# Will this change to a Trainium2 kernel pass its check?

The kernel runs 3 model parts in a row (amd135, samvit, qwen05) on the 8 cores of one Trainium2 chip. It is written with Tile and Bass and kept as a source tree under src/, which a build step joins into one file. The check builds it, runs it in the instruction-level simulator with the race detector on, and compares the outputs with a reference. The source before the change passes.

## The change

~~~diff
--- a/src/amd135/feed.py
+++ b/src/amd135/feed.py
@@ -1,5 +1,5 @@
 from src.common import attention, mlp, norm, outproj, stream
-from src.common.mlp import DOWN, EXPAND
+from src.common.mlp import DOWN, EXPAND, FLIP
 from src.amd135.config import EPS, GAIN_M, PIECES, WIDTH
 def pe(k, w, loads):
     s, sb = k.s, k.sb
@@ -9,7 +9,7 @@
     outproj.join(k, w["o"], (4, 5), None)
     for i in range(2):
         k.nc.tensor.wait_ge(s.summed, i + 1)
-        norm.flip_blocks(k, sb.xn, i, 2 + i)
+        norm.flip_blocks(k, sb.xn, i, FLIP[i])
     def both(n):
         for i, signal in enumerate((s.gate_done, s.up_done)):
             stream.arrived(k, w, 4 + 3 * n + i, loads)
@@ -33,7 +33,7 @@
     nc, s, sb = k.nc, k.s, k.sb
     outproj.mix_operand(k, nc.scalar.copy, nc.scalar.wait_ge, 0)
     outproj.mix_operand(k, nc.scalar.copy, nc.scalar.wait_ge, 1)
-    nc.scalar.wait_ge(s.summed, 2)
+    nc.scalar.wait_ge(s.widened, 2)
     norm.square(k, sb.x[:], sb.hid[:].rearrange("p a f -> p (a f)")[:, 0:768], st)
     nc.scalar.wait_ge(s.scaled, 1)
     for n in range(PIECES):
@@ -43,17 +43,16 @@
     mlp.hid_out(k, PIECES - 1)
 def dve(k, st, gain, last):
     nc, s, sb = k.nc, k.s, k.sb
+    outproj.add_residual(k, sb.xn, (0, 1), s.joined, 1, s.summed)
     for i in range(2):
-        nc.vector.wait_ge(s.joined, i + 1)
-        outproj.residual(k, i, i, s.summed, sb.xn)
-    for i in range(2):
-        norm.gain_blocks(k, sb.hT2, gain, i, 2 + i)
+        norm.gain_blocks(k, sb.hT2, gain, i, FLIP[i])
+    outproj.add_residual(k, sb.x, (0, 1), s.joined, 1, s.widened)
     nc.vector.wait_ge(s.scaled, 1)
     for n in range(PIECES):
         mlp.gate_times_up(k, n, st[:, 4:5])
-    for i, bank in enumerate(DOWN):
-        nc.vector.wait_ge(s.down_done, 2 * (PIECES - 1) + i + 1)
-        outproj.residual(k, bank, i, s.summed_f, sb.xb, not last)
+    outproj.add_residual(k, sb.xb, DOWN, s.down_done, 2 * PIECES - 1, s.next_in)
+    if not last:
+        outproj.add_residual(k, sb.x, DOWN, s.down_done, 2 * PIECES - 1, s.next_x)
 def run(k, layer, w, loads, last):
     s, sb, bank = k.s, k.sb, k.whole
     st, gain = sb.stats_m, sb.gains[:, GAIN_M[layer] : GAIN_M[layer] + 6]
@@ -61,7 +60,7 @@
         (s.mix_flipped, 2): [sb.mixF[:], sb.mixH[:]],
         (s.mix_ready, 2): [],
         (s.joined, 2): [sb.mixT[:], w["o"][:]],
-        (s.summed, 2): [], (s.cleared, 1): [sb.kq[:]],
+        (s.summed, 2): [], (s.widened, 2): [], (s.cleared, 1): [sb.kq[:]],
         (s.squared, 1): [], (s.scaled, 1): [sb.minus_half[:]], (s.pool_step, 3): [],
         (s.flipped, 2): [sb.xn[:]],
         (s.operand, 2): [sb.gains[:]],
@@ -72,8 +71,10 @@
         (s.hid_flipped, PIECES): [sb.hid[:], sb.tables[:]],
         (s.hid_ready, PIECES): [bank[4], bank[5]],
         (s.down_done, 2 * PIECES): [w[6 + 3 * n][:] for n in range(PIECES)] + [sb.hidT[:]],
-        (s.summed_f, 2): [sb.x[:], sb.xb[:], bank[6], bank[7]],
+        (s.next_in, 2): [sb.x[:], sb.xb[:], bank[6], bank[7]],
     }
+    if not last:
+        done[(s.next_x, 2)] = [sb.x[:], bank[6], bank[7]]
     with k.tc.tile_critical(name=f"amd{layer}_feed", done=done):
         pe(k, w, loads)
         act(k, st)
--- a/src/common/mlp.py
+++ b/src/common/mlp.py
@@ -1,7 +1,9 @@
 from src.common.kinds import ACT, BF, OP
-EXPAND, FLIP, DOWN = ((0, 1), (2, 3)), (4, 5), (6, 7)
+EXPAND, FLIP, DOWN = ((2, 3), (0, 1)), (4, 5), (6, 7)
 def expand(k, n, w, bank, signal, first_waits, row=None):
     nc, sb, s = k.nc, k.sb, k.s
+    if n == 1:
+        nc.tensor.wait_ge(s.widened, 2)
     if n >= 2:
         nc.tensor.wait_ge(s.hid_done, n - 1)
     for b in range(6):
--- a/src/common/outproj.py
+++ b/src/common/outproj.py
@@ -33,13 +33,10 @@
                 p, at = row
                 last = nc.tensor.matmul(out, lhsT=sb.ones[p : p + 1, :], rhs=sb.rows[p : p + 1, at + c.start : at + c.stop], start=False, stop=True)
             last.then_inc(s.joined, 1)
-def residual(k, bank, i, signal, narrow=None, wide=True):
+def add_residual(k, out, banks, ready, first, signal):
     nc, x = k.nc, k.sb.x
-    c = slice(384 * i, 384 * i + 384)
-    ps = k.banks[bank][:, 0:384]
-    if narrow is not None:
-        last = nc.vector.tensor_tensor(narrow[:, c], ps, x[:, c], OP.add)
-    if wide:
-        last = nc.vector.tensor_tensor(x[:, c], ps, x[:, c], OP.add)
-    last.then_inc(signal, 1)
+    for i, bank in enumerate(banks):
+        c = slice(384 * i, 384 * i + 384)
+        nc.vector.wait_ge(ready, first + i)
+        nc.vector.tensor_tensor(out[:, c], k.banks[bank][:, 0:384], x[:, c], OP.add).then_inc(signal, 1)
 
--- a/src/common/signals.py
+++ b/src/common/signals.py
@@ -3,7 +3,7 @@
     "squared scaled pool_step flipped operand "
     "projected evacuated turn_step turned split heads_out values_out "
     "scored maxed rowed row_copied spread raised mixed inverted normed cleared "
-    "mix_flipped mix_ready joined summed summed_f gate_done up_done bent bent_twice hid_done hid_flipped hid_ready down_done "
+    "mix_flipped mix_ready joined summed widened next_in next_x gate_done up_done bent bent_twice hid_done hid_flipped hid_ready down_done "
     "down_step centered aggregated"
 ).split()
 RING = 16
--- a/src/samvit/feed.py
+++ b/src/samvit/feed.py
@@ -10,7 +10,7 @@
     outproj.join(k, w["o"], (4, 5), ROWS["o"])
     for i in range(2):
         k.nc.tensor.wait_ge(s.centered, i + 1)
-        norm.flip_blocks(k, sb.xn, i, 2 + i)
+        norm.flip_blocks(k, sb.xn, i, FLIP[i])
     def up(n):
         stream.arrived(k, w, 4 + 2 * n, loads)
         mlp.expand(k, n, w[4 + 2 * n], EXPAND[n % 2][0], s.up_done, n == 0, ROW_UP[n])
@@ -41,21 +41,17 @@
         nc.scalar.activation(sb.hid[:, n % 2, :], k.banks[EXPAND[n % 2][0]], ACT.Gelu_apprx_tanh).then_inc(s.hid_done, 1)
 def dve(k, st, gain, bias):
     nc, s, sb = k.nc, k.s, k.sb
-    for i in range(2):
-        nc.vector.wait_ge(s.joined, i + 1)
-        outproj.residual(k, i, i, s.summed)
-    nc.vector.wait_ge(s.summed, 2)
+    outproj.add_residual(k, sb.x, (0, 1), s.joined, 1, s.widened)
+    nc.vector.wait_ge(s.widened, 2)
     norm.moments(k, sb.x, st)
     norm.center(k, sb.x, sb.xn, st)
     for i in range(2):
-        norm.gain_bias_blocks(k, sb.hT2, gain, bias, i, 2 + i)
+        norm.gain_bias_blocks(k, sb.hT2, gain, bias, i, FLIP[i])
     for n in range(PIECES):
         nc.vector.wait_ge(s.hid_flipped, n + 1)
         ps = k.banks[FLIP[n % 2]][:, 0:256].bitcast(BF)
         nc.vector.tensor_copy(sb.hidT[:, n % 3].rearrange("p b t -> p (b t)"), ps).then_inc(s.hid_ready, 1)
-    for i, bank in enumerate(DOWN):
-        nc.vector.wait_ge(s.down_done, 2 * (PIECES - 1) + i + 1)
-        outproj.residual(k, bank, i, s.summed_f, sb.xb, False)
+    outproj.add_residual(k, sb.xb, DOWN, s.down_done, 2 * PIECES - 1, s.next_in)
 def run(k, w, loads):
     s, sb, bank = k.s, k.sb, k.whole
     st = sb.stats_m
@@ -64,7 +60,7 @@
         (s.mix_flipped, 2): [sb.mixF[:], sb.mixH[:]],
         (s.mix_ready, 2): [],
         (s.joined, 2): [sb.mixT[:], w["o"][:]],
-        (s.summed, 2): [],
+        (s.widened, 2): [],
         (s.aggregated, 2): [], (s.squared, 1): [], (s.scaled, 1): [sb.minus_half[:]], (s.pool_step, 1): [],
         (s.centered, 2): [st[:]],
         (s.flipped, 2): [sb.xn[:]],
@@ -74,7 +70,7 @@
         (s.hid_flipped, PIECES): [sb.hid[:], sb.tables[:]],
         (s.hid_ready, PIECES): [bank[4], bank[5]],
         (s.down_done, 2 * PIECES): [w[5 + 2 * n][:] for n in range(PIECES)] + [sb.hidT[:], sb.rows[:], sb.ones[:]],
-        (s.summed_f, 2): [sb.x[:], sb.xb[:], bank[6], bank[7]],
+        (s.next_in, 2): [sb.x[:], sb.xb[:], bank[6], bank[7]],
     }
     with k.tc.tile_critical(name="sam_feed", done=done):
         stream.refill(k, loads, done)
~~~

## Review

The change rewrites the residual sums, the bank order EXPAND and the semaphore names. Which engine orders, waits and done entries does src/amd135/feed.py hold before the change?

~~~text
$ cat -n src/amd135/feed.py | sed -n '1,80p'
1	from src.common import attention, mlp, norm, outproj, stream
2	from src.common.mlp import DOWN, EXPAND
3	from src.amd135.config import EPS, GAIN_M, PIECES, WIDTH
4	def pe(k, w, loads):
5	    s, sb = k.s, k.sb
6	    outproj.flip_full(k)
7	    outproj.join(k, w["o"], (0, 1, 2, 3))
8	    outproj.flip_half(k)
9	    outproj.join(k, w["o"], (4, 5), None)
10	    for i in range(2):
11	        k.nc.tensor.wait_ge(s.summed, i + 1)
12	        norm.flip_blocks(k, sb.xn, i, 2 + i)
13	    def both(n):
14	        for i, signal in enumerate((s.gate_done, s.up_done)):
15	            stream.arrived(k, w, 4 + 3 * n + i, loads)
16	            mlp.expand(k, n, w[4 + 3 * n + i], EXPAND[n % 2][i], signal, n == 0 and i == 0)
17	    def down(n):
18	        stream.arrived(k, w, 6 + 3 * n, loads)
19	        mlp.contract(k, n, w[6 + 3 * n], n == PIECES - 1)
20	    both(0)
21	    both(1)
22	    mlp.flip_hid(k, 0)
23	    both(2)
24	    down(0)
25	    mlp.flip_hid(k, 1)
26	    both(3)
27	    mlp.flip_hid(k, 2)
28	    down(1)
29	    down(2)
30	    mlp.flip_hid(k, 3)
31	    down(3)
32	def act(k, st):
33	    nc, s, sb = k.nc, k.s, k.sb
34	    outproj.mix_operand(k, nc.scalar.copy, nc.scalar.wait_ge, 0)
35	    outproj.mix_operand(k, nc.scalar.copy, nc.scalar.wait_ge, 1)
36	    nc.scalar.wait_ge(s.summed, 2)
37	    norm.square(k, sb.x[:], sb.hid[:].rearrange("p a f -> p (a f)")[:, 0:768], st)
38	    nc.scalar.wait_ge(s.scaled, 1)
39	    for n in range(PIECES):
40	        mlp.bend_gate(k, n, st[:, 3:4])
41	        if n:
42	            mlp.hid_out(k, n - 1)
43	    mlp.hid_out(k, PIECES - 1)
44	def dve(k, st, gain, last):
45	    nc, s, sb = k.nc, k.s, k.sb
46	    for i in range(2):
47	        nc.vector.wait_ge(s.joined, i + 1)
48	        outproj.residual(k, i, i, s.summed, sb.xn)
49	    for i in range(2):
50	        norm.gain_blocks(k, sb.hT2, gain, i, 2 + i)
51	    nc.vector.wait_ge(s.scaled, 1)
52	    for n in range(PIECES):
53	        mlp.gate_times_up(k, n, st[:, 4:5])
54	    for i, bank in enumerate(DOWN):
55	        nc.vector.wait_ge(s.down_done, 2 * (PIECES - 1) + i + 1)
56	        outproj.residual(k, bank, i, s.summed_f, sb.xb, not last)
57	def run(k, layer, w, loads, last):
58	    s, sb, bank = k.s, k.sb, k.whole
59	    st, gain = sb.stats_m, sb.gains[:, GAIN_M[layer] : GAIN_M[layer] + 6]
60	    done = {
61	        (s.mix_flipped, 2): [sb.mixF[:], sb.mixH[:]],
62	        (s.mix_ready, 2): [],
63	        (s.joined, 2): [sb.mixT[:], w["o"][:]],
64	        (s.summed, 2): [], (s.cleared, 1): [sb.kq[:]],
65	        (s.squared, 1): [], (s.scaled, 1): [sb.minus_half[:]], (s.pool_step, 3): [],
66	        (s.flipped, 2): [sb.xn[:]],
67	        (s.operand, 2): [sb.gains[:]],
68	        (s.gate_done, PIECES): [w[4 + 3 * n][:] for n in range(PIECES)],
69	        (s.up_done, PIECES): [w[5 + 3 * n][:] for n in range(PIECES)] + [sb.hT2[:]],
70	        (s.bent, PIECES): [], (s.bent_twice, PIECES): [],
71	        (s.hid_done, PIECES): [sb.gated[:], st[:], bank[0], bank[2]],
72	        (s.hid_flipped, PIECES): [sb.hid[:], sb.tables[:]],
73	        (s.hid_ready, PIECES): [bank[4], bank[5]],
74	        (s.down_done, 2 * PIECES): [w[6 + 3 * n][:] for n in range(PIECES)] + [sb.hidT[:]],
75	        (s.summed_f, 2): [sb.x[:], sb.xb[:], bank[6], bank[7]],
76	    }
77	    with k.tc.tile_critical(name=f"amd{layer}_feed", done=done):
78	        pe(k, w, loads)
79	        act(k, st)
80	        norm.scale(k, st, WIDTH, EPS, True)
~~~

The file and the removed residual in the change show that summed used to come after both sums of a half, that hid_done releases bank[0] and bank[2], and that summed_f releases x, xb, bank[6] and bank[7]. What do expand, flip_hid, contract and the gate functions wait for in src/common/mlp.py?

~~~text
$ cat -n src/common/mlp.py | sed -n '1,80p'
1	from src.common.kinds import ACT, BF, OP
2	EXPAND, FLIP, DOWN = ((0, 1), (2, 3)), (4, 5), (6, 7)
3	def expand(k, n, w, bank, signal, first_waits, row=None):
4	    nc, sb, s = k.nc, k.sb, k.s
5	    if n >= 2:
6	        nc.tensor.wait_ge(s.hid_done, n - 1)
7	    for b in range(6):
8	        if first_waits and b in (0, 3):
9	            nc.tensor.wait_ge(s.operand, 1 + b // 3)
10	        last = nc.tensor.matmul(k.banks[bank], lhsT=sb.hT2[:, b, :], rhs=w[:, b, :], start=b == 0, stop=b == 5 and row is None)
11	    if row is not None:
12	        p, c = row
13	        last = nc.tensor.matmul(k.banks[bank], lhsT=sb.ones[p : p + 1, :], rhs=sb.rows[p : p + 1, c : c + 512], start=False, stop=True)
14	    last.then_inc(signal, 1)
15	def flip_hid(k, n):
16	    nc, sb, s = k.nc, k.sb, k.s
17	    nc.tensor.wait_ge(s.hid_done, n + 1)
18	    if n >= 2:
19	        nc.tensor.wait_ge(s.hid_ready, n - 1)
20	    ps = k.banks[FLIP[n % 2]][:, 0:256].bitcast(BF)
21	    for b in range(4):
22	        last = nc.tensor.transpose(ps[:, b * 128 : b * 128 + 128], sb.hid[:, n % 2, b * 128 : b * 128 + 128], sb.ident)
23	    last.then_inc(s.hid_flipped, 1)
24	def contract(k, n, w, last_piece, row=None):
25	    nc, sb, s = k.nc, k.sb, k.s
26	    nc.tensor.wait_ge(s.hid_ready, n + 1)
27	    for i, bank in enumerate(DOWN):
28	        c = slice(i * 384, i * 384 + 384)
29	        for b in range(4):
30	            last = nc.tensor.matmul(
31	                k.banks[bank][:, 0:384], lhsT=sb.hidT[:, n % 3, b, :], rhs=w[:, b, c],
32	                start=n == 0 and b == 0, stop=last_piece and b == 3 and row is None,
33	            )
34	        if last_piece and row is not None:
35	            p, at = row
36	            last = nc.tensor.matmul(k.banks[bank][:, 0:384], lhsT=sb.ones[p : p + 1, :], rhs=sb.rows[p : p + 1, at + c.start : at + c.stop], start=False, stop=True)
37	        last.then_inc(s.down_done, 1)
38	def bend_gate(k, n, half_scale):
39	    nc, sb, s = k.nc, k.sb, k.s
40	    nc.scalar.wait_ge(s.gate_done, n + 1)
41	    if n >= 2:
42	        nc.scalar.wait_ge(s.hid_done, n - 1)
43	    nc.scalar.activation(sb.gated[:, n % 2, :], k.banks[EXPAND[n % 2][0]], ACT.Tanh, scale=half_scale).then_inc(s.bent, 1)
44	def hid_out(k, n):
45	    nc, sb, s = k.nc, k.sb, k.s
46	    nc.scalar.wait_ge(s.hid_flipped, n + 1)
47	    ps = k.banks[FLIP[n % 2]][:, 0:256].bitcast(BF)
48	    nc.scalar.copy(sb.hidT[:, n % 3].rearrange("p b t -> p (b t)"), ps).then_inc(s.hid_ready, 1)
49	def gate_times_up(k, n, half_square):
50	    nc, sb, s = k.nc, k.sb, k.s
51	    g, u = (k.banks[b] for b in EXPAND[n % 2])
52	    t = sb.gated[:, n % 2, :]
53	    nc.vector.wait_ge(s.bent, n + 1)
54	    nc.vector.scalar_tensor_tensor(t, t, 1.0, g, OP.add, OP.mult).then_inc(s.bent_twice, 1)
55	    nc.vector.wait_ge(s.bent_twice, n + 1)
56	    nc.vector.wait_ge(s.up_done, n + 1)
57	    if n >= 2:
58	        nc.vector.wait_ge(s.hid_flipped, n - 1)
59	    nc.vector.scalar_tensor_tensor(sb.hid[:, n % 2, :], t, half_square, u, OP.mult, OP.mult).then_inc(s.hid_done, 1)
~~~

The change splits the two sums of a half into xn and x. Which waits and counts do join, the flips and residual hold in src/common/outproj.py?

~~~text
$ cat -n src/common/outproj.py | sed -n '1,50p'
1	from src.common.kinds import BF, OP
2	def flip_full(k):
3	    nc, sb, s = k.nc, k.sb, k.s
4	    ps = k.banks[2][:, 0:256].bitcast(BF)
5	    flat = sb.mixF[:].rearrange("p r f -> p (r f)")
6	    for b in range(4):
7	        last = nc.tensor.transpose(ps[:, b * 128 : b * 128 + 128], flat[:, b * 128 : b * 128 + 128], sb.ident)
8	    last.then_inc(s.mix_flipped, 1)
9	def flip_half(k):
10	    nc, sb, s = k.nc, k.sb, k.s
11	    ps = k.banks[3][:, 0:128].bitcast(BF)
12	    for r in range(8):
13	        j, p = r // 2, r % 2
14	        rows, c = slice(64 * (j % 2), 64 * (j % 2) + 64), 128 * (j // 2) + 64 * p
15	        last = nc.tensor.transpose(ps[rows, c : c + 64], sb.mixH[:, r, :], sb.ident[0:64, 0:64])
16	    last.then_inc(s.mix_flipped, 1)
17	def mix_operand(k, copy, wait, part):
18	    sb, s = k.sb, k.s
19	    wait(s.mix_flipped, part + 1)
20	    lo, hi = ((0, 4), (4, 6))[part]
21	    ps = k.banks[2 + part][:, 0 : 64 * (hi - lo)].bitcast(BF)
22	    copy(sb.mixT[:, lo:hi, :].rearrange("p b t -> p (b t)"), ps).then_inc(s.mix_ready, 1)
23	def join(k, w, blocks, row=None):
24	    nc, sb, s = k.nc, k.sb, k.s
25	    nc.tensor.wait_ge(s.mix_ready, 1 if blocks[0] == 0 else 2)
26	    for n in range(2):
27	        c = slice(n * 384, n * 384 + 384)
28	        out = k.banks[n][:, 0:384]
29	        for b in blocks:
30	            last = nc.tensor.matmul(out, lhsT=sb.mixT[:, b, :], rhs=w[:, b, c], start=b == 0, stop=b == 5 and row is None)
31	        if blocks[-1] == 5:
32	            if row is not None:
33	                p, at = row
34	                last = nc.tensor.matmul(out, lhsT=sb.ones[p : p + 1, :], rhs=sb.rows[p : p + 1, at + c.start : at + c.stop], start=False, stop=True)
35	            last.then_inc(s.joined, 1)
36	def residual(k, bank, i, signal, narrow=None, wide=True):
37	    nc, x = k.nc, k.sb.x
38	    c = slice(384 * i, 384 * i + 384)
39	    ps = k.banks[bank][:, 0:384]
40	    if narrow is not None:
41	        last = nc.vector.tensor_tensor(narrow[:, c], ps, x[:, c], OP.add)
42	    if wide:
43	        last = nc.vector.tensor_tensor(x[:, c], ps, x[:, c], OP.add)
44	    last.then_inc(signal, 1)
~~~

src/amd135/feed.py and the change show that norm.flip_blocks and norm.gain_blocks took banks 2 and 3 and now take banks 4 and 5. What do these functions, square and scale wait for and signal in src/common/norm.py?

~~~text
$ cat -n src/common/norm.py | sed -n '1,80p'
1	from src.common.kinds import ACT, BF, OP
2	def square(k, x, junk, st):
3	    k.nc.scalar.activation(junk, x, ACT.Square, accum_out=st[:, 0:1]).then_inc(k.s.squared, 1)
4	def scale(k, st, width, eps, halves):
5	    nc, s, n = k.nc, k.s, st.shape[0]
6	    nc.gpsimd.wait_ge(s.squared, 1)
7	    nc.gpsimd.tensor_scalar(st[:, 1:2], st[:, 0:1], 1.0 / width, eps, OP.mult, OP.add).then_inc(s.pool_step, 1)
8	    nc.gpsimd.wait_ge(s.pool_step, 1)
9	    last = nc.gpsimd.tensor_tensor(st[:, 2:3], st[:, 1:2], k.sb.minus_half[0:n], OP.pow)
10	    if halves:
11	        last.then_inc(s.pool_step, 1)
12	        nc.gpsimd.wait_ge(s.pool_step, 2)
13	        nc.gpsimd.tensor_scalar(st[:, 3:4], st[:, 2:3], 0.5, None, OP.mult).then_inc(s.pool_step, 1)
14	        nc.gpsimd.wait_ge(s.pool_step, 3)
15	        last = nc.gpsimd.tensor_tensor(st[:, 4:5], st[:, 3:4], st[:, 2:3], OP.mult)
16	    last.then_inc(s.scaled, 1)
17	def flip_blocks(k, x, i, bank):
18	    ps = k.banks[bank].bitcast(BF)
19	    for b in range(3):
20	        c = (3 * i + b) * 128
21	        last = k.nc.tensor.transpose(ps[:, b * 128 : b * 128 + 128], x[:, c : c + 128], k.sb.ident)
22	    last.then_inc(k.s.flipped, 1)
23	def gain_blocks(k, hT, gain, i, bank):
24	    nc, s = k.nc, k.s
25	    nc.vector.wait_ge(s.flipped, i + 1)
26	    ps = k.banks[bank][:, 0:192].bitcast(BF).rearrange("p (b t) -> p b t", b=3)
27	    g = gain[:, 3 * i : 3 * i + 3].unsqueeze(2).to_broadcast([128, 3, 128])
28	    nc.vector.tensor_tensor(hT[:, 3 * i : 3 * i + 3, :], ps, g, OP.mult).then_inc(s.operand, 1)
29	def moments(k, x, st):
30	    nc, s = k.nc, k.s
31	    for i in range(2):
32	        nc.vector.bn_stats(st[:, 6 * i : 6 * i + 6], x[:, 384 * i : 384 * i + 384]).then_inc(s.aggregated, 1)
33	    nc.vector.wait_ge(s.aggregated, 2)
34	    nc.vector.bn_aggr(st[:, 12:14], st[:, 0:12]).then_inc(s.squared, 1)
35	def deviation_scale(k, st, eps):
36	    nc, s = k.nc, k.s
37	    nc.gpsimd.wait_ge(s.squared, 1)
38	    nc.gpsimd.tensor_scalar(st[:, 14:15], st[:, 13:14], eps, None, OP.add).then_inc(s.pool_step, 1)
39	    nc.gpsimd.wait_ge(s.pool_step, 1)
40	    nc.gpsimd.tensor_tensor(st[:, 15:16], st[:, 14:15], k.sb.minus_half[:], OP.pow).then_inc(s.scaled, 1)
41	def center(k, x, xn, st):
42	    nc, s = k.nc, k.s
43	    nc.vector.wait_ge(s.scaled, 1)
44	    for i in range(2):
45	        c = slice(384 * i, 384 * i + 384)
46	        nc.vector.tensor_scalar(xn[:, c], x[:, c], st[:, 12:13], st[:, 15:16], OP.subtract, OP.mult).then_inc(s.centered, 1)
47	def gain_bias_blocks(k, hT, gain, bias, i, bank):
48	    nc, s = k.nc, k.s
49	    nc.vector.wait_ge(s.flipped, i + 1)
50	    ps = k.banks[bank][:, 0:192].bitcast(BF)
51	    for b in range(3):
52	        n = 3 * i + b
53	        last = nc.vector.tensor_scalar(hT[:, n, :], ps[:, b * 128 : b * 128 + 128], gain[:, n : n + 1], bias[:, n : n + 1], OP.mult, OP.add)
54	    last.then_inc(s.operand, 1)
~~~

The change shows the amd135 side, whose done dictionary gains widened and next_in, and next_x when not last. What order and done entries does src/samvit/feed.py hold before the change?

~~~text
$ cat -n src/samvit/feed.py | sed -n '1,80p'
1	from src.common import mlp, norm, outproj, stream
2	from src.common.kinds import ACT, BF
3	from src.common.mlp import DOWN, EXPAND, FLIP
4	from src.samvit.config import BIAS_M, EPS, GAIN_M, PIECES, ROW_UP, ROWS
5	def pe(k, w, loads):
6	    s, sb = k.s, k.sb
7	    outproj.flip_full(k)
8	    outproj.join(k, w["o"], (0, 1, 2, 3))
9	    outproj.flip_half(k)
10	    outproj.join(k, w["o"], (4, 5), ROWS["o"])
11	    for i in range(2):
12	        k.nc.tensor.wait_ge(s.centered, i + 1)
13	        norm.flip_blocks(k, sb.xn, i, 2 + i)
14	    def up(n):
15	        stream.arrived(k, w, 4 + 2 * n, loads)
16	        mlp.expand(k, n, w[4 + 2 * n], EXPAND[n % 2][0], s.up_done, n == 0, ROW_UP[n])
17	    def down(n):
18	        stream.arrived(k, w, 5 + 2 * n, loads)
19	        mlp.contract(k, n, w[5 + 2 * n], n == PIECES - 1, ROWS["down"])
20	    up(0)
21	    up(1)
22	    for n in range(3):
23	        mlp.flip_hid(k, n)
24	        up(n + 2)
25	        down(n)
26	    mlp.flip_hid(k, 3)
27	    up(5)
28	    mlp.flip_hid(k, 4)
29	    down(3)
30	    down(4)
31	    mlp.flip_hid(k, 5)
32	    down(5)
33	def act(k):
34	    nc, s, sb = k.nc, k.s, k.sb
35	    outproj.mix_operand(k, nc.scalar.copy, nc.scalar.wait_ge, 0)
36	    outproj.mix_operand(k, nc.scalar.copy, nc.scalar.wait_ge, 1)
37	    for n in range(PIECES):
38	        nc.scalar.wait_ge(s.up_done, n + 1)
39	        if n >= 2:
40	            nc.scalar.wait_ge(s.hid_flipped, n - 1)
41	        nc.scalar.activation(sb.hid[:, n % 2, :], k.banks[EXPAND[n % 2][0]], ACT.Gelu_apprx_tanh).then_inc(s.hid_done, 1)
42	def dve(k, st, gain, bias):
43	    nc, s, sb = k.nc, k.s, k.sb
44	    for i in range(2):
45	        nc.vector.wait_ge(s.joined, i + 1)
46	        outproj.residual(k, i, i, s.summed)
47	    nc.vector.wait_ge(s.summed, 2)
48	    norm.moments(k, sb.x, st)
49	    norm.center(k, sb.x, sb.xn, st)
50	    for i in range(2):
51	        norm.gain_bias_blocks(k, sb.hT2, gain, bias, i, 2 + i)
52	    for n in range(PIECES):
53	        nc.vector.wait_ge(s.hid_flipped, n + 1)
54	        ps = k.banks[FLIP[n % 2]][:, 0:256].bitcast(BF)
55	        nc.vector.tensor_copy(sb.hidT[:, n % 3].rearrange("p b t -> p (b t)"), ps).then_inc(s.hid_ready, 1)
56	    for i, bank in enumerate(DOWN):
57	        nc.vector.wait_ge(s.down_done, 2 * (PIECES - 1) + i + 1)
58	        outproj.residual(k, bank, i, s.summed_f, sb.xb, False)
59	def run(k, w, loads):
60	    s, sb, bank = k.s, k.sb, k.whole
61	    st = sb.stats_m
62	    gain, bias = (sb.gains[:, c : c + 6] for c in (GAIN_M, BIAS_M))
63	    done = {
64	        (s.mix_flipped, 2): [sb.mixF[:], sb.mixH[:]],
65	        (s.mix_ready, 2): [],
66	        (s.joined, 2): [sb.mixT[:], w["o"][:]],
67	        (s.summed, 2): [],
68	        (s.aggregated, 2): [], (s.squared, 1): [], (s.scaled, 1): [sb.minus_half[:]], (s.pool_step, 1): [],
69	        (s.centered, 2): [st[:]],
70	        (s.flipped, 2): [sb.xn[:]],
71	        (s.operand, 2): [sb.gains[:]],
72	        (s.up_done, PIECES): [w[4 + 2 * n][:] for n in range(PIECES)] + [sb.hT2[:]],
73	        (s.hid_done, PIECES): [bank[0], bank[2]],
74	        (s.hid_flipped, PIECES): [sb.hid[:], sb.tables[:]],
75	        (s.hid_ready, PIECES): [bank[4], bank[5]],
76	        (s.down_done, 2 * PIECES): [w[5 + 2 * n][:] for n in range(PIECES)] + [sb.hidT[:], sb.rows[:], sb.ones[:]],
77	        (s.summed_f, 2): [sb.x[:], sb.xb[:], bank[6], bank[7]],
78	    }
79	    with k.tc.tile_critical(name="sam_feed", done=done):
80	        stream.refill(k, loads, done)
~~~

src/amd135/feed.py shows done passed to tile_critical with sb.x under two signals after the change, when not last. Where do src/ and its sections use tile_critical, the bank list whole, and semaphore clears?

~~~text
$ grep -rnE 'tile_critical|whole|banks\b.*=|sem_clear|clear|open_signals' src
src/qwen05/layer.py:43:            nc.tensor.matmul(k.banks[bank][0:TOKENS, 0:n], lhsT=q.t_hT[:, b, :], rhs=q.qkv[:, b, c : c + n], start=b == 0, stop=False)
src/qwen05/layer.py:44:        nc.tensor.matmul(k.banks[bank][0:TOKENS, 0:n], lhsT=sb.ones[0:1, 0:TOKENS], rhs=sb.qwen_rows[0:1, c : c + n], start=False, stop=True)
src/qwen05/layer.py:64:    nc.tensor.matmul(k.banks[1][:, 0:2], lhsT=q.t_qk[:, 896:1024], rhs=sb.own_cols[:], start=True, stop=True)
src/qwen05/layer.py:66:        nc.tensor.matmul(k.banks[2][0:1, 128 * b : 128 * b + 128], lhsT=sb.own_cols[:, b : b + 1], rhs=q.t_v[:], start=True, stop=True)
src/qwen05/layer.py:79:            nc.tensor.matmul(k.banks[n][rows, :], lhsT=q.t_q_blocks[:, b, :], rhs=sb.cacheT[:, b, 512 * n : 512 * n + 512], start=True, stop=True)
src/qwen05/layer.py:80:        nc.tensor.matmul(k.banks[4][rows, 0:1], lhsT=q.t_q_blocks[:, b, :], rhs=q.t_new_kT[:, b : b + 1], start=True, stop=True)
src/qwen05/layer.py:82:        nc.vector.tensor_reduce(st[:, 4 + i : 5 + i], k.whole[2 * i][0:64], FREE, OP.max)
src/qwen05/layer.py:87:        nc.scalar.activation(q.t_probs[:, 1024 * i : 1024 * i + 1024], k.whole[2 * i][0:64], ACT.Exp, bias=st[:, 7:8], scale=0.125, accum_out=st[:, 8 + i : 9 + i])
src/qwen05/layer.py:88:    nc.scalar.activation(st[:, 10:11], k.banks[4][0:64, 0:1], ACT.Exp, bias=st[:, 7:8], scale=0.125)
src/qwen05/layer.py:96:    nc.tensor.matmul(k.banks[4][0:1, 0:64], lhsT=q.t_new_p[:], rhs=sb.ident[0:64, 0:64], start=True, stop=True)
src/qwen05/layer.py:101:            nc.tensor.matmul(k.banks[6][rows, 0:128], lhsT=q.t_probsT[:, t, rows], rhs=q.past_v[:, b, :, t, :], start=t == 0, stop=False)
src/qwen05/layer.py:102:        nc.tensor.matmul(k.banks[6][rows, 0:128], lhsT=q.t_new_pT[0:1, rows], rhs=q.t_new_v[0:1, b, :], start=False, stop=True)
src/qwen05/layer.py:133:                nc.tensor.matmul(k.banks[bank][:, 16 * f : 16 * f + 16], lhsT=w[:, b, 128 * f : 128 * f + 128], rhs=q.t_hT[:, b, :], start=b == 0, stop=b == BLOCKS - 1)
src/qwen05/layer.py:154:        nc.tensor.matmul(k.banks[i][0:TOKENS, 0:448], lhsT=sb.sum_cores[:], rhs=q.t_parts[:, c], start=True, stop=True)
src/samvit/feed.py:60:    s, sb, bank = k.s, k.sb, k.whole
src/samvit/feed.py:79:    with k.tc.tile_critical(name="sam_feed", done=done):
src/samvit/loads.py:3:from src.common.stream import Piece, head_rows, rows_of, whole
src/samvit/loads.py:8:        w[n] = Piece(k, f"sam_{n}", i, [128, 6, 768], [(whole, rows_of(ins[f"samvit_w_{n}"][:, :]))])
src/samvit/loads.py:12:        w[4 + 2 * n] = Piece(k, f"sam_up{n}", 4 + 2 * n, [128, 6, 512], [(whole, rows_of(ins["samvit_w_up"][:, c]))])
src/samvit/loads.py:13:        w[5 + 2 * n] = Piece(k, f"sam_down{n}", 5 + 2 * n, [128, 4, 768], [(whole, rows_of(ins["samvit_w_down"][c, :]))])
src/samvit/attend.py:29:    with k.tc.tile_critical(name="sam_attend", done=done):
src/samvit/heads.py:13:    with k.tc.tile_critical(name="sam_heads", done=done):
src/schedule.py:6:from src.common.signals import open_signals
src/schedule.py:58:    k = SimpleNamespace(tc=tc, nc=nc, ins=ins, outs=outs, arena=arena, sb=arena.sb, banks=arena.banks, whole=arena.whole, s=open_signals(tc))
src/common/norm.py:26:    ps = k.banks[bank][:, 0:192].bitcast(BF).rearrange("p (b t) -> p b t", b=3)
src/common/arena.py:77:    banks = [t[:, c : c + 512] for t in twos for c in (0, 512)] + [t[:] for t in ones]
src/common/arena.py:78:    whole = [t[:] for t in twos for _ in range(2)] + [t[:] for t in ones]
src/common/arena.py:79:    return SimpleNamespace(base=base, total=total, start=start, sb=put, banks=banks, whole=whole)
src/common/stream.py:12:def whole(t):
src/common/stream.py:22:    with k.tc.tile_critical(name=name, done=done):
src/common/mlp.py:10:        last = nc.tensor.matmul(k.banks[bank], lhsT=sb.hT2[:, b, :], rhs=w[:, b, :], start=b == 0, stop=b == 5 and row is None)
src/common/mlp.py:13:        last = nc.tensor.matmul(k.banks[bank], lhsT=sb.ones[p : p + 1, :], rhs=sb.rows[p : p + 1, c : c + 512], start=False, stop=True)
src/common/mlp.py:31:                k.banks[bank][:, 0:384], lhsT=sb.hidT[:, n % 3, b, :], rhs=w[:, b, c],
src/common/mlp.py:36:            last = nc.tensor.matmul(k.banks[bank][:, 0:384], lhsT=sb.ones[p : p + 1, :], rhs=sb.rows[p : p + 1, at + c.start : at + c.stop], start=False, stop=True)
src/common/mlp.py:43:    nc.scalar.activation(sb.gated[:, n % 2, :], k.banks[EXPAND[n % 2][0]], ACT.Tanh, scale=half_scale).then_inc(s.bent, 1)
src/common/signals.py:5:    "scored maxed rowed row_copied spread raised mixed inverted normed cleared "
src/common/signals.py:10:def open_signals(tc):
src/common/attention.py:30:    scores = k.whole[PAIRS[i % 2][0]][:, 0 : columns(tile)]
src/common/attention.py:39:        last = nc.tensor.matmul(k.banks[ROW_BANKS[c]][64:65, 128 * n : 128 * n + 128], lhsT=sb.negmax[:, i : i + 1], rhs=sb.ident, start=True, stop=True)
src/common/attention.py:62:    nc.scalar.activation(sb.probs[:, j % PROBS, t.lo : t.hi], k.banks[KEY_BANKS[j % 2]][:, t.lo : t.hi], ACT.Exp, scale=0.125).then_inc(s.raised, 1)
(55 lines in all)
~~~

src/amd135/feed.py shows that done maps a pair of semaphore and count to a list of tiles. Do the pages under docs/ describe tile_critical and done, so that a tile in two entries can be judged?

~~~text
$ grep -rnE 'tile_critical|done=|alloc_semaphore' docs
(library or docs, not printed)
~~~

02-tile.md, line 147, treats a tile that stands under several keys of done as finished once each of them is reached. What do the page's lines on done say for x under next_in and next_x?

~~~text
$ cat -n docs/trainium-docs/programming-models/02-tile.md | sed -n '116,180p'
(library or docs, not printed)
~~~

The page lines on done are the key rule for x under next_in and next_x. The grep shows that src/schedule.py opens the signals and builds k. In which order does it run the sections?

~~~text
$ cat -n src/schedule.py | sed -n '1,80p'
1	from types import SimpleNamespace
2	from concourse import mybir
3	from src.common import attention, consts, exchange, stream
4	from src.common.arena import open_arena
5	from src.common.kinds import OP
6	from src.common.signals import open_signals
7	from src.amd135 import attend as amd_attend
8	from src.amd135 import config as amd_config
9	from src.amd135 import feed as amd_feed
10	from src.amd135 import heads as amd_heads
11	from src.amd135 import loads as amd_loads
12	from src.samvit import attend as sam_attend
13	from src.samvit import config as sam_config
14	from src.samvit import feed as sam_feed
15	from src.samvit import heads as sam_heads
16	from src.samvit import loads as sam_loads
17	from src.qwen05 import layer as qwen
18	from src.qwen05 import load as qwen_load
19	from src.qwen05.plan import open_plan
20	IN_ORDER = {mybir.EngineType.PE, mybir.EngineType.Activation, mybir.EngineType.SP, mybir.EngineType.Pool}
21	def gains_late(ins):
22	    sam = [(ins[f"samvit_{n}"][:], at - 24) for n, at in (("g_a", sam_config.GAIN_A), ("b_a", sam_config.BIAS_A), ("g_m", sam_config.GAIN_M), ("b_m", sam_config.BIAS_M))]
23	    return sam + [(ins["qwen05_g_a"][:], qwen.GAIN_A - 24), (ins["qwen05_g_m"][:], qwen.GAIN_M - 24)]
24	def prologue(k):
25	    nc, sb, ins = k.nc, k.sb, k.ins
26	    nc.scalar.dma_start(out=sb.xb[:], in_=ins["amd135_x"][:, :])
27	    consts.load_gains(k, sb.gains_raw, nc.scalar, [(ins["amd135_g_a"][:, :], 0), (ins["amd135_g_m"][:, :], 12)])
28	    consts.load_tables(k)
29	    nc.scalar.dma_start(out=sb.cos[:, 0, :], in_=ins["amd135_cos"][:, :])
30	    nc.scalar.dma_start(out=sb.sin[:, 1, :], in_=ins["amd135_sin"][:, :])
31	    nc.vector.tensor_copy(sb.x[:], sb.xb[:])
32	    attention.prepare(k)
33	    consts.gains_to_columns(k, sb.gains_raw, 24, 0, 5)
34	    nc.vector.tensor_copy(sb.cos[:, 1, :], sb.cos[:, 0, :])
35	    nc.vector.tensor_scalar(sb.sin[:, 0, :], sb.sin[:, 1, :], -1.0, None, OP.mult)
36	def later_tables(k):
37	    consts.load_gains(k, k.sb.gains_late, k.nc.gpsimd, gains_late(k.ins))
38	    sam_loads.bias_rows(k)
39	    sam_loads.position_biases(k)
40	    qwen_load.small_tables(k)
41	def store(k, out):
42	    k.nc.sync.dma_start(out=out[:, :].rearrange("(r p) f -> p r f", r=8), in_=k.sb.gather[:])
43	def transformer(k, heads, attend, feed, shared=(), beside=None, between=None):
44	    with exchange.open_attention(k, shared) as cc:
45	        heads()
46	        exchange.send_heads(k, cc)
47	        if beside:
48	            beside(cc)
49	        attend()
50	        exchange.send_full_mix(k, cc)
51	        exchange.send_half_mix(k, cc)
52	    if between:
53	        between()
54	    feed()
55	def run(tc, ins, outs):
56	    nc = tc.nc
57	    arena = open_arena(nc)
58	    k = SimpleNamespace(tc=tc, nc=nc, ins=ins, outs=outs, arena=arena, sb=arena.sb, banks=arena.banks, whole=arena.whole, s=open_signals(tc))
59	    a0, a1, w = amd_loads.pieces(k, 0), amd_loads.pieces(k, 1), sam_loads.pieces(k)
60	    s = k.s
61	    def now(w, *places):
62	        return [(w[p], None, 0) for p in places]
63	    def heard(w, *places):
64	        first, *rest = places
65	        return [(w[first], s.scored, 1)] + now(w, *rest)
66	    def joined(w, *places):
67	        first, *rest = places
68	        return [(w[first], s.joined, 2)] + now(w, *rest)
69	    with tc.manual_schedule(engines=IN_ORDER):
70	        k.pid = nc.gpsimd.partition_id()
71	        k.odd = k.pid % 2
72	        prologue(k)
73	        stream.start(k, "stream", now(a0, *"kqvo"))
74	        transformer(
75	            k, lambda: amd_heads.run(k, 0, a0, []),
76	            lambda: amd_attend.run(k, 0, heard(a0, *range(4, 12))),
77	            lambda: amd_feed.run(k, 0, a0, joined(a0, 12, 13, 14, 15) + now(a1, *"kqvo"), False),
78	            beside=lambda cc: later_tables(k), between=lambda: consts.gains_to_columns(k, k.sb.gains_late, 38, 24, 5),
79	        )
80	        transformer(
~~~

The page treats a tile under several keys as finished once each is reached, which supports x, bank[6] and bank[7] under next_in and next_x. schedule.py runs amd_heads, and banks 6 and 7 are the DOWN banks that the last sums of the change read. Which entry waits and done entries does src/amd135/heads.py have?

~~~text
$ cat -n src/amd135/heads.py | sed -n '1,75p'
1	from src.common import norm, qkv, stream
2	from src.amd135.config import EPS, GAIN_A, WIDTH
3	def run(k, layer, w, loads):
4	    nc, sb, s = k.nc, k.sb, k.s
5	    st, gain = sb.stats_a, sb.gains[:, GAIN_A[layer] : GAIN_A[layer] + 6]
6	    done = qkv.finished(k, w, True)
7	    done[(s.projected, 6)] += [st[:]]
8	    done[(s.split, 4)] += [sb.xb[:], sb.x[:], sb.xn[:]]
9	    done[(s.operand, 2)] += [sb.gains[:], sb.minus_half[:]]
10	    done |= {(s.squared, 1): [], (s.scaled, 1): [], (s.pool_step, 1): [], (s.flipped, 2): []}
11	    with k.tc.tile_critical(name=f"amd{layer}_heads", done=done):
12	        stream.refill(k, loads, done)
13	        for i in range(2):
14	            norm.flip_blocks(k, sb.xb, i, 6 + i)
15	        norm.square(k, sb.x[:], sb.xn[:, 0:768], st)
16	        norm.scale(k, st, WIDTH, EPS, False)
17	        for i in range(2):
18	            norm.gain_blocks(k, sb.hT, gain, i, 6 + i)
19	        qkv.pe(k, w, None)
20	        qkv.act(k, st[:, 2:3])
21	        qkv.dve(k, True)
~~~

The grep shows that attention.py has KEY_BANKS read by ACT under raised, and flip_blocks in the feed section now writes banks 4 and 5 earlier. Which raised count releases banks 4 and 5?

~~~text
$ cat -n src/common/attention.py | sed -n '80,150p'
80	    nc.vector.wait_ge(s.mixed, tiles)
81	    nc.vector.reciprocal(inverse, sums[:, :, 64]).then_inc(s.inverted, 1)
82	    nc.vector.wait_ge(s.inverted, c + 1)
83	    for lo, hi, out in chunk.outs:
84	        last = nc.vector.tensor_tensor(out, sums[lo:hi, :, 0:64], inverse[lo:hi].unsqueeze(2).to_broadcast([hi - lo, 4, 64]), OP.mult)
85	    last.then_inc(s.normed, 1)
86	def placed(chunks):
87	    out = []
88	    for c, chunk in enumerate(chunks):
89	        out += [(chunk, c, len(out))] * len(chunk.keys)
90	    return out
91	def pe(k, chunks, order):
92	    of = placed(chunks)
93	    for step, i in order:
94	        if step == "s":
95	            score(k, chunks[i // 4].queries[i % 4], i)
96	        elif step == "r":
97	            maxima_to_rows(k, i)
98	        else:
99	            chunk, c, first = of[i]
100	            if step == "k":
101	                spread(k, chunk.keys[i - first], i, c)
102	            else:
103	                mix(k, chunk.keys[i - first], i, c, first)
104	def act(k, chunks, order):
105	    of = placed(chunks)
106	    for step, i in order:
107	        if step == "c":
108	            copy_rows(k, chunks[i], i)
109	        else:
110	            raise_up(k, of[i][0].keys[i - of[i][2]], i)
111	def dve(k, chunks, order):
112	    ends = [len(chunks[0].keys)]
113	    for chunk in chunks[1:]:
114	        ends.append(ends[-1] + len(chunk.keys))
115	    for step, i in order:
116	        if step == "t":
117	            find_max(k, chunks[i // 4].queries[i % 4], i)
118	        else:
119	            normalize(k, chunks[i], i, ends[i])
120	def clear_rows(k):
121	    k.nc.gpsimd.wait_ge(k.s.scaled, 1)
122	    k.nc.gpsimd.memset(k.sb.queries[64:65], 0.0).then_inc(k.s.cleared, 1)
123	def finished(k, chunks, constants):
124	    s, sb, bank = k.s, k.sb, k.whole
125	    n = sum(len(c.keys) for c in chunks)
126	    return {
127	        (s.scored, 12): [],
128	        (s.maxed, 12): [bank[0], bank[2]],
129	        (s.rowed, 3): [sb.negmax[:]],
130	        (s.row_copied, 3): [],
131	        (s.spread, n): [sb.kq[:], sb.tables[:], *(t[:] for t in constants)],
132	        (s.raised, n): [bank[4], bank[5]],
133	        (s.mixed, n): [sb.vals[:], sb.probs[:]],
134	        (s.inverted, 3): [],
135	        (s.normed, 2): [sb.mix_full[:]],
136	        (s.normed, 3): [sb.mix_half[:], sb.inverse[:], bank[6], bank[7]],
137	    }
138	def prepare(k):
139	    nc, sb = k.nc, k.sb
140	    nc.vector.memset(sb.kq[64:128], 0.0)
141	    nc.vector.memset(sb.kq[64:65, :, 0:256], 1.0)
142	    nc.vector.memset(sb.send_v[:, :, 64:130:65], 1.0)
~~~

schedule.py, line 78, calls gains_to_columns with index 5 right before the first feed, where flip_blocks now writes bank 5. Which engines write and read that bank in gains_to_columns?

~~~text
$ grep -rnE 'def gains_to_columns|transpose\(|tensor_copy\(gains|k\.banks\[bank\]|sb\.gains\[' src/common/consts.py
32:def gains_to_columns(k, raw, n, first, bank):
34:    ps = k.banks[bank][:, 0 : n // 2].bitcast(BF)
35:    nc.tensor.transpose(ps, raw[0:n, :], sb.ident[0:n, 0:n])
36:    nc.vector.tensor_copy(sb.gains[:, first : first + n], ps)
~~~

attention.py, line 132, releases banks 4 and 5 after raised; consts.py, lines 35 and 36, uses PE and DVE. Does the changed kernel pass?

## Verdict

1. The change writes xn before x, flips into FLIP, swaps EXPAND, and splits the last xb and x sums. Previously summed followed both sums, and the first expand followed both reads of banks 0 and 1.
2. Banks 0 and 1: the x sums may still read them, but expand at n == 1 waits for widened 2 in both feeds. Banks 2 and 3 at n == 0: join waited for mix_ready 2.
3. Banks 4 and 5: flip_hid follows hid_done, which follows expand behind operand 2, hence the gain reads. On entry, attention.py line 132 and Tile's ordering of consts.py lines 35-36 cover prior uses.
4. x: square waits for widened 2; the final DVE sums follow scaled, hence square. samvit's moments wait for widened 2. The DVE sums write x after reading it, as in the old residual, with which the source passes.
5. Section edge, the weightiest risk: x, bank[6] and bank[7] stand under next_in and next_x. Tile requires every key, so layer 1's square and flips wait for both; xb needs next_in alone. The last layer neither lists nor adds next_x.
6. Waits: gain_blocks waits for flipped, and amd135's flips wait for summed; widened precedes scaled and piece 1. No cycle appears. Counts 2P-1 and 2P match contract.
7. Semaphores grow by two; the remaining budget was not shown. The kernel likely passes.

Forecast: passes.

## The check

~~~text
tile_stack_amd135_samvit_qwen05.py: 27 modules, 1360 lines
Relative error of output 0 in the simulator: 6.249e-03
Relative error of output 1 in the simulator: 7.863e-03
Relative error of output 2 in the simulator: 8.676e-03
1 passed
~~~

## What the pass rests on

The result shows a pass, with relative errors from 6.249e-03 to 8.676e-03. The safety of the later x sums rests most on the widened wait in expand, since operand comes ahead of them on DVE. Does anything else order the amd135 reads of banks 0 and 1 before the second expand?

In amd135/feed.py DVE adds x from banks 0 and 1 after gain_blocks has signalled operand. PE needs operand 2 for the first expand in banks 2 and 3, and the second expand then overwrites banks 0 and 1. The widened wait at n == 1 in mlp.py holds PE until both x sums have read them; summed covers the earlier xn sums alone. Without it those DVE reads and PE writes have no order, so the race detector should report a data race.

~~~diff
--- a/src/common/mlp.py
+++ b/src/common/mlp.py
@@ -2,8 +2,6 @@
 EXPAND, FLIP, DOWN = ((2, 3), (0, 1)), (4, 5), (6, 7)
 def expand(k, n, w, bank, signal, first_waits, row=None):
     nc, sb, s = k.nc, k.sb, k.s
-    if n == 1:
-        nc.tensor.wait_ge(s.widened, 2)
     if n >= 2:
         nc.tensor.wait_ge(s.hid_done, n - 1)
     for b in range(6):
~~~

The race detector likely reports a RaceCondition in the first amd135 feed section, between the DVE tensor_tensor reading the bank pair 0 and 1 and the PE matmul of the second expand.

~~~text
tile_stack_amd135_samvit_qwen05.py: 27 modules, 1358 lines
E   concourse.bass_interp.WorkerRaceCondition: Worker process crashed during simulation: 1 (exit code 1), 2 (exit code 1), 3 (exit code 1), 4 (exit code 1), 5 (exit code 1), 6 (exit code 1), 7 (exit code 1), 8 (exit code 1)
E   Worker 1 raised bass_rust.PsumBankConflict: PSUM bank conflict (core 0): PE WRITE(banks01) and the earlier DVE READ(banks01) both use PSUM bank 0, partitions 0-31, and nothing orders them: the earlier instruction is DVE instruction #58 and engine PE is only synchronized with DVE instructions through #57. Two engines may not access one 2048-byte PSUM bank within the same 32-partition quadrant at the same time, reads included and whether or not their bytes overlap (here partitions 0-127 on DVE and 0-127 on PE): the bank is one single-ported RAM per partition and the hardware does not arbitrate. On trn2 the NEFF runs to completion and NRT reports TRAINIUM_NC_ERROR_TYPE_PSUM_COLLISION (NRT_EXEC_COMPLETED_WITH_ERR, code 1004), a colliding read can return corrupted data and a colliding Activation or DVE write is mostly dropped; measured for every pairing of a PE write, an Activation read or write and a DVE read or write in one block, clean across quadrants and across banks. Order the two with a semaphore wait, or put them on different banks. (neuron-cc's scheduler fences such pairs, in
E   Prior Instruction I-945 : DVE TensorTensor wait:S[joined]>=1 out=[dt.float32@timed_kernel/x_94_set:[[768, 128], [1, 384]]] in=[dt.float32@banks01_set:[[1024, 128], [1, 384]], dt.float32@timed_kernel/x_94_set:[[768, 128], [1, 384]]] op=AluOpType.add  update:S[widened]++1 layer=timed_kernel
E   Current Instruction I-799 :  PE Matmult wait:S[ring7]>=16 out=[dt.float32@banks01_set:[[1024, 128], [1, 512]]] in=[dt.bfloat16@timed_kernel/amd0_gate1_148_set:[[3072, 128], [1, 512]], dt.bfloat16@timed_kernel/hT2_113_set:[[768, 128], [1, 128]]] start_tensor_calc=True stop_tensor_calc=False tile_size=(128, 128) tile_position=(0, 0)  layer=timed_kernel
E   Prior READ AP: PhysicalAccessPattern(ap=[[1024, 128], [1, 384]], offset=0, dtype=dt.float32, dynamic_ap_info=None, memref='banks01', memsetref='banks01_set', shape_register=None, bass_ap=None)
E   Current WRITE AP: PhysicalAccessPattern(ap=[[1024, 128], [1, 512]], offset=0, dtype=dt.float32, dynamic_ap_info=None, memref='banks01', memsetref='banks01_set', shape_register=None, bass_ap=None)
E   Prior Instruction Traceback:
E     File "test_sim_stack_amd135_samvit_qwen05.py", line 1161, in test_tile_stack_amd135_samvit_qwen05
E       _rtest()
E     File "test_sim_stack_amd135_samvit_qwen05.py", line 867, in test_tile_stack_amd135_samvit_qwen05
E       _ret = tile_stack_amd135_samvit_qwen05_kernel(tc, ins, outs)
E     File "src/main.py:16, in tile_stack_amd135_samvit_qwen05_kernel
E       schedule__run(tc, ins, outs)
E     File "src/schedule.py:74, in schedule__run
E       schedule__transformer(
E     File "src/schedule.py:54, in schedule__transformer
E       feed()
E     File "src/schedule.py:77, in <lambda>
E       lambda: amd135_feed__run(k, 0, a0, joined(a0, 12, 13, 14, 15) + now(a1, *"kqvo"), False),
E     File "src/amd135/feed.py:83, in amd135_feed__run
E       amd135_feed__dve(k, st, gain, last)
E     File "src/amd135/feed.py:49, in amd135_feed__dve
E       common_outproj__add_residual(k, sb.x, (0, 1), s.joined, 1, s.widened)
E     File "src/common/outproj.py:41, in common_outproj__add_residual
E       nc.vector.tensor_tensor(out[:, c], k.banks[bank][:, 0:384], x[:, c], common_kinds__OP.add).then_inc(signal, 1)
E   Current Instruction Traceback:
E     File "test_sim_stack_amd135_samvit_qwen05.py", line 1161, in test_tile_stack_amd135_samvit_qwen05
E       _rtest()
E     File "test_sim_stack_amd135_samvit_qwen05.py", line 867, in test_tile_stack_amd135_samvit_qwen05
E       _ret = tile_stack_amd135_samvit_qwen05_kernel(tc, ins, outs)
E     File "src/main.py:16, in tile_stack_amd135_samvit_qwen05_kernel
E       schedule__run(tc, ins, outs)
E     File "src/schedule.py:74, in schedule__run
E       schedule__transformer(
E     File "src/schedule.py:54, in schedule__transformer
E       feed()
E     File "src/schedule.py:77, in <lambda>
E       lambda: amd135_feed__run(k, 0, a0, joined(a0, 12, 13, 14, 15) + now(a1, *"kqvo"), False),
E     File "src/amd135/feed.py:79, in amd135_feed__run
E       amd135_feed__pe(k, w, loads)
...
E       common_mlp__expand(k, n, w[4 + 3 * n + i], common_mlp__EXPAND[n % 2][i], signal, n == 0 and i == 0)
E     File "src/common/mlp.py:10, in common_mlp__expand
E       last = nc.tensor.matmul(k.banks[bank], lhsT=sb.hT2[:, b, :], rhs=w[:, b, :], start=b == 0, stop=b == 5 and row is None)
E   (The other workers' errors are in this exception's `raised`, and on stderr.)
1 failed
~~~

## Why

In src/amd135/feed.py, DVE issues the x sums from banks 0 and 1 after gain_blocks, which raises operand, so operand no longer covers those reads. The second expand in src/common/mlp.py overwrites the two banks, and its wait for widened 2 holds PE until both x sums have signalled. With that wait the check passed. Without it the check failed with a PsumBankConflict: layer 0's first x sum, DVE instruction #58, was unordered with the PE matmul on amd0_gate1, since PE was synchronized only through #57. The runs do not isolate the samvit feed or the next_in and next_x entries.

In amd135's feed, PE's first overwrite of banks 0 and 1 after the residual sums held when PE had waited for a DVE signal raised with or after the last sum, and failed when the latest DVE signal it had waited for preceded the x sums.

Read before the verdict: src/amd135/feed.py:1-80, src/common/mlp.py:1-80, src/common/outproj.py:1-50, src/common/norm.py:1-80, src/samvit/feed.py:1-80, docs/trainium-docs/programming-models/02-tile.md:116-180, src/schedule.py:1-80, src/amd135/heads.py:1-75, src/common/attention.py:80-150.
